# Will this change to a Trainium2 kernel pass its check?

The kernel runs 3 model parts in a row (pythia1b, helium, granmoe) on the 8 cores of one Trainium2 chip. It is written with Tile and Bass and kept as a source tree under src/, which a build step joins into one file. The check builds it, runs it in the instruction-level simulator with the race detector on, and compares the outputs with a reference. The source before the change passes.

## The change

~~~diff
--- a/src/helium/gate.py
+++ b/src/helium/gate.py
@@ -8,34 +8,26 @@
     for h, w in enumerate((p.w_gate, p.w_up)):
         inst = nc.tensor.matmul(out[0:n, ROWS * h:ROWS * (h + 1)], lhsT=w[j][:, r, P * f:P * f + n], rhs=p.h[j][:, r, :], start=i + h == 0, stop=i == K - 1, skip_group_check=True)
     return inst
-def even(k, s, gains):
+def products(k, s, gains, between):
     nc, p = k.nc, k.he
     banks = k.banks.hold(s, len(FF))
-    for i in range(K // 2):
-        wait(nc.tensor, gains[i])
+    for i in range(K - LAST):
+        if i in between:
+            between[i](k.pe.up(inst))
+        wait(nc.tensor, gains[i], k.mark.get(("weights", i)))
         for f, bank in enumerate(banks):
             if i == 0:
                 wait(nc.tensor, bank.free)
             inst = step(k, f, bank.f, i)
-    s.frees(k.pe.up(inst), p.w_gate[0], p.w_up[0], p.h[0])
-    return banks
-def odd(k, s, banks, gains, between):
-    nc, p = k.nc, k.he
-    for i in range(K // 2, K - LAST):
-        if i in between:
-            between[i]()
-        wait(nc.tensor, gains[i - K // 2])
-        for f, bank in enumerate(banks):
-            step(k, f, bank.f, i)
-    wait(nc.tensor, *gains[-LAST:])
+    wait(nc.tensor, *gains[K - LAST:], k.mark["weights", K - LAST])
     marks = []
     for f, bank in enumerate(banks):
         for i in range(K - LAST, K):
             inst = step(k, f, bank.f, i)
         marks.append(k.pe.up(inst))
-    s.frees(marks[-1], p.w_gate[1], p.w_up[1], p.h[1])
+    s.frees(marks[-1], *p.w_gate, *p.w_up, *p.h)
     k.banks.release(banks)
-    return [(s.uses(bank), mark) for bank, mark in zip(banks, marks)]
+    return list(zip(banks, marks))
 def scale(k, f, bank, done, root):
     nc, p, n = k.nc, k.he, FF[f]
     g, u = p.g[f % 2], p.u[f % 2]
--- a/src/schedule.py
+++ b/src/schedule.py
@@ -89,28 +89,26 @@
         up.tiles(k, s, EARLY, (1, 2))
         wait(k.nc.sync, (k.pe, k.pe.n))
         k.stream.run(s, granmoe_load.cache(k, "v")[2:])
-        up.tiles(k, s, EARLY, (3,))
-    k.x.gather_tiles(p.y[0][:], p.own[LATE][0][:])
+        up.tiles(k, s, EARLY, (3, 4, 5))
+        fold.tile_on_dve(k, s, LATE, 1)
+    for j in range(2):
+        k.x.gather_tiles(p.y[j][:], p.own[LATE][j][:])
 def helium(k):
     nc, p = k.nc, k.py
     with Section(k) as s:
-        last = [(f, *up.product(k, s, EARLY, f)) for f in (4, 5, 6, 7)]
-        for one in last[:3]:
-            up.finish(k, s, EARLY, *one)
+        last = [(f, *up.product(k, s, EARLY, f)) for f in (6, 7)]
+        up.finish(k, s, EARLY, *last[0])
         gains = helium_norm.gains(k, s, 0)
-        up.finish(k, s, EARLY, *last[3])
-        fold.tile_on_dve(k, s, LATE, 1)
-        banks = gate.even(k, s, gains)
-        rest_of_weights(k, s, gains[0], last[3][-1])
-    k.x.gather_tiles(p.y[1][:], p.own[LATE][1][:])
-    with Section(k) as s:
+        up.finish(k, s, EARLY, *last[1])
+        gains += helium_norm.gains(k, s, 1)
         nc.scalar.preload_act_table(ACT.Sqrt)
-        gains = helium_norm.gains(k, s, 1)
+        wait(nc.scalar, last[1][-1])
         total = helium_norm.squares(k, s)
         roots = []
-        made = gate.odd(k, s, banks, gains, {
-            9: lambda: rows.turn(k, s, p.own[LATE], (0, 1), p.rows[LATE], p.rows[LATE][:, :, 0]),
-            10: lambda: roots.append(helium_norm.root(k, s, total)),
+        made = gate.products(k, s, gains, {
+            2: lambda mark: rest_of_weights(k, s, mark, last[1][-1]),
+            6: lambda _: rows.turn(k, s, p.own[LATE], (0, 1), p.rows[LATE], p.rows[LATE][:, :, 0]),
+            10: lambda _: roots.append(helium_norm.root(k, s, total)),
         })
         gate.finish(k, s, made, roots[0])
     rows.send(k, p.late_rows, p.rows[LATE])
@@ -123,9 +121,11 @@
     with Section(k) as s:
         helium_down.tiles(k, s, range(8, 16))
         output.zeros(k, s)
-def rest_of_weights(k, s, here, up_done):
-    wait(k.nc.sync, here)
-    k.stream.run(s, helium_load.gate_up(k, 1))
+def rest_of_weights(k, s, mark, up_done):
+    wait(k.nc.sync, mark)
+    marks = k.stream.run(s, helium_load.gate_up(k, 1))
+    for half in range(2):
+        k.mark["weights", 8 + 4 * half] = marks[2 * half:2 * half + 2]
     for engine in (k.nc.sync, k.nc.gpsimd):
         wait(engine, up_done)
     k.stream.run(s, helium_load.down(k) + granmoe_load.output(k))
~~~

## Review

The diff rewrites the functions helium and rest_of_weights in src/schedule.py and moves a gather_tiles call. What does the file show around those hunks before the change, and which Section, stream and mark calls surround them?

~~~text
$ cat -n src/schedule.py | sed -n '60,139p'
60	        up.tiles(k, s, LATE, (1, 2))
61	        mix.turn(k, s, LATE)
62	        up.tiles(k, s, LATE, (3,))
63	        mix.values(k, s, LATE)
64	        up.tiles(k, s, LATE, (4,))
65	        mix.turn(k, s, EARLY)
66	        up.tiles(k, s, LATE, (5,))
67	        mix.values(k, s, EARLY)
68	        up.tiles(k, s, LATE, (6, 7))
69	        s.frees(k.mark["scores"], p.q, p.k)
70	    with Section(k) as s:
71	        tables.residual(k, s)
72	        rotation.spread(k, s)
73	    rotation.emit(k)
74	    with Section(k) as s:
75	        down.tiles(k, s, LATE, EVEN)
76	    k.x.scatter_parts(p.recv[LATE][0][:], p.part[LATE][0][:])
77	    values = granmoe_load.cache(k, "v")
78	    with Section(k) as s:
79	        wait(k.nc.sync, down.tiles(k, s, LATE, ODD[:4]))
80	        k.stream.run(s, values[:2])
81	        down.tiles(k, s, LATE, ODD[4:])
82	    k.x.scatter_parts(p.recv[LATE][1][:], p.part[LATE][1][:])
83	def late_exchange(k):
84	    p = k.py
85	    with Section(k) as s:
86	        up.tiles(k, s, EARLY, (0,))
87	        wait(k.nc.vector, k.mark["hid", EARLY, 0])
88	        fold.tile_on_dve(k, s, LATE, 0)
89	        up.tiles(k, s, EARLY, (1, 2))
90	        wait(k.nc.sync, (k.pe, k.pe.n))
91	        k.stream.run(s, granmoe_load.cache(k, "v")[2:])
92	        up.tiles(k, s, EARLY, (3,))
93	    k.x.gather_tiles(p.y[0][:], p.own[LATE][0][:])
94	def helium(k):
95	    nc, p = k.nc, k.py
96	    with Section(k) as s:
97	        last = [(f, *up.product(k, s, EARLY, f)) for f in (4, 5, 6, 7)]
98	        for one in last[:3]:
99	            up.finish(k, s, EARLY, *one)
100	        gains = helium_norm.gains(k, s, 0)
101	        up.finish(k, s, EARLY, *last[3])
102	        fold.tile_on_dve(k, s, LATE, 1)
103	        banks = gate.even(k, s, gains)
104	        rest_of_weights(k, s, gains[0], last[3][-1])
105	    k.x.gather_tiles(p.y[1][:], p.own[LATE][1][:])
106	    with Section(k) as s:
107	        nc.scalar.preload_act_table(ACT.Sqrt)
108	        gains = helium_norm.gains(k, s, 1)
109	        total = helium_norm.squares(k, s)
110	        roots = []
111	        made = gate.odd(k, s, banks, gains, {
112	            9: lambda: rows.turn(k, s, p.own[LATE], (0, 1), p.rows[LATE], p.rows[LATE][:, :, 0]),
113	            10: lambda: roots.append(helium_norm.root(k, s, total)),
114	        })
115	        gate.finish(k, s, made, roots[0])
116	    rows.send(k, p.late_rows, p.rows[LATE])
117	    with Section(k) as s:
118	        down.tiles(k, s, EARLY, EVEN)
119	    k.x.scatter_parts(p.recv[EARLY][0][:], p.part[EARLY][0][:])
120	    with Section(k) as s:
121	        helium_down.tiles(k, s, range(8))
122	    k.x.scatter_parts(k.he.recv[0][:], k.he.part[0][:])
123	    with Section(k) as s:
124	        helium_down.tiles(k, s, range(8, 16))
125	        output.zeros(k, s)
126	def rest_of_weights(k, s, here, up_done):
127	    wait(k.nc.sync, here)
128	    k.stream.run(s, helium_load.gate_up(k, 1))
129	    for engine in (k.nc.sync, k.nc.gpsimd):
130	        wait(engine, up_done)
131	    k.stream.run(s, helium_load.down(k) + granmoe_load.output(k))
132	    wait(k.nc.sync, keys.pad(k, s))
133	    k.stream.run(s, granmoe_load.cache(k, "k") + granmoe_load.projections(k))
134	def granmoe(k):
135	    p, he = k.py, k.he
136	    with Section(k) as s:
137	        down.tiles(k, s, EARLY, ODD[:1])
138	        helium_fold.tile(k, s, 0)
139	    k.x.send(k.gr.y1[:], he.own[0][:, LAST], repeat="R p t -> S p R t")
~~~

schedule.py lines 94-133 show gate.even and gate.odd, with rest_of_weights waiting on gains[0] and gate_up(k, 1) streamed afterwards. From the diff's hunk in src/helium/gate.py: what do the whole functions there show of K, LAST, banks.hold, s.frees, s.uses, scale and finish?

~~~text
$ cat -n src/helium/gate.py | sed -n '1,80p'
1	from src.common.names import ACT, ALU, P
2	from src.common.order import wait
3	from src.helium.config import FF, K, ROWS
4	LAST = 4
5	def step(k, f, out, i):
6	    nc, p, n = k.nc, k.he, FF[f]
7	    j, r = divmod(i, 8)
8	    for h, w in enumerate((p.w_gate, p.w_up)):
9	        inst = nc.tensor.matmul(out[0:n, ROWS * h:ROWS * (h + 1)], lhsT=w[j][:, r, P * f:P * f + n], rhs=p.h[j][:, r, :], start=i + h == 0, stop=i == K - 1, skip_group_check=True)
10	    return inst
11	def even(k, s, gains):
12	    nc, p = k.nc, k.he
13	    banks = k.banks.hold(s, len(FF))
14	    for i in range(K // 2):
15	        wait(nc.tensor, gains[i])
16	        for f, bank in enumerate(banks):
17	            if i == 0:
18	                wait(nc.tensor, bank.free)
19	            inst = step(k, f, bank.f, i)
20	    s.frees(k.pe.up(inst), p.w_gate[0], p.w_up[0], p.h[0])
21	    return banks
22	def odd(k, s, banks, gains, between):
23	    nc, p = k.nc, k.he
24	    for i in range(K // 2, K - LAST):
25	        if i in between:
26	            between[i]()
27	        wait(nc.tensor, gains[i - K // 2])
28	        for f, bank in enumerate(banks):
29	            step(k, f, bank.f, i)
30	    wait(nc.tensor, *gains[-LAST:])
31	    marks = []
32	    for f, bank in enumerate(banks):
33	        for i in range(K - LAST, K):
34	            inst = step(k, f, bank.f, i)
35	        marks.append(k.pe.up(inst))
36	    s.frees(marks[-1], p.w_gate[1], p.w_up[1], p.h[1])
37	    k.banks.release(banks)
38	    return [(s.uses(bank), mark) for bank, mark in zip(banks, marks)]
39	def scale(k, f, bank, done, root):
40	    nc, p, n = k.nc, k.he, FF[f]
41	    g, u = p.g[f % 2], p.u[f % 2]
42	    wait(nc.vector, done, root, k.mark.get(("g", f % 2)))
43	    m = k.dve.up(nc.vector.tensor_tensor(out=g[0:n], in0=bank.f[0:n, 0:ROWS], in1=p.root[0:n], op=ALU.mult))
44	    wait(nc.scalar, m)
45	    b = k.act.up(nc.scalar.activation(out=g[0:n], in_=g[0:n], func=ACT.Silu))
46	    bank.free = k.dve.up(nc.vector.tensor_tensor(out=u[0:n], in0=bank.f[0:n, ROWS:2 * ROWS], in1=p.root[0:n], op=ALU.mult))
47	    return b, bank.free
48	def multiply(k, s, f, *marks):
49	    nc, p, n = k.nc, k.he, FF[f]
50	    g, u = p.g[f % 2], p.u[f % 2]
51	    wait(nc.vector, *marks)
52	    there = k.dve.up(nc.vector.tensor_tensor(out=p.hid[f][0:n], in0=g[0:n], in1=u[0:n], op=ALU.mult))
53	    k.mark["g", f % 2] = there
54	    s.frees(there, p.hid[f], g, u, p.root)
55	def finish(k, s, made, root):
56	    before = None
57	    for f, (bank, done) in enumerate(made):
58	        marks = scale(k, f, bank, done, root)
59	        if before:
60	            multiply(k, s, *before)
61	        before = (f, *marks)
62	    multiply(k, s, *before)
~~~

schedule.py lines 94-133 show the helium section calling gains and squares, and rest_of_weights calling gate_up. From the names mark, gate_up, gains, squares, w_gate, w_up and p.y in the diff: where does src/ set and use each of them?

~~~text
$ grep -rnE '"weights"|gate_up|def gains|def squares|w_gate|w_up|\.y\[|he\.h\b|p\.h\b|LAST\b|self\.mark|class Stream|class Section|class Banks|def run|def hold|def order' src
src/main.py:9:        "pythia1b_w_up": cols, "pythia1b_b_up": (SPLIT,), "pythia1b_w_down": rows,
src/main.py:10:        "helium_w_gate": cols, "helium_w_up": cols, "helium_w_down": rows,
src/schedule.py:10:from src.helium.config import LAST
src/schedule.py:16:def run(tc, ins, outs):
src/schedule.py:54:        k.stream.run(s, helium_load.gate_up(k, 0))
src/schedule.py:93:    k.x.gather_tiles(p.y[0][:], p.own[LATE][0][:])
src/schedule.py:105:    k.x.gather_tiles(p.y[1][:], p.own[LATE][1][:])
src/schedule.py:128:    k.stream.run(s, helium_load.gate_up(k, 1))
src/schedule.py:139:    k.x.send(k.gr.y1[:], he.own[0][:, LAST], repeat="R p t -> S p R t")
src/common/banks.py:8:class Banks:
src/common/banks.py:17:    def hold(self, section, n):
src/common/stream.py:3:class Stream:
src/common/stream.py:22:    def run(self, s, loads):
src/common/order.py:25:class Section:
src/common/kernel.py:15:        self.mark = {}
src/pythia1b/plan.py:14:        self.w_up = [a("mlp", 8192 * (1 + i), f"w_up{i}", [P, 4, 1024], BF, (0, 6)) for i in range(4)]
src/pythia1b/up.py:11:    pairs = [(p.w_up[c // 4][:, c % 4, f * P:(f + 1) * P], p.hm[:, c, first:first + n]) for c in range(K)]
src/pythia1b/up.py:13:    s.frees(done, p.hm, *p.w_up)
src/pythia1b/load.py:29:    loads = [(t, t[:], quads(w("w_up")[512 * i:512 * i + 512, :])) for i, t in enumerate(p.w_up)]
src/granmoe/norm.py:8:    h = k.dve.up(nc.vector.tensor_tensor(out=p.h[:], in0=p.y1[:], in1=gain, op=ALU.mult))
src/granmoe/norm.py:9:    s.frees(h, p.y1, p.h)
src/granmoe/project.py:9:        done = matmul.group(k, bank, bank.f[:, ROWS * i:ROWS * (i + 1)], [(w[:, c, :], p.h[:, c, :]) for c in range(K)], h)
src/granmoe/project.py:13:    s.frees(done, p.h, p.w_q, p.w_kv)
src/helium/down.py:10:    row, part = k.py.y[d % 2], p.part[d // 8]
src/helium/norm.py:5:def gains(k, s, j):
src/helium/norm.py:7:    marks = [k.dve.up(nc.vector.tensor_scalar_mul(p.h[j][:, r, :], k.py.y[j][:, r, :], k.col("helium_g_m", 2 * r + j))) for r in range(8)]
src/helium/norm.py:8:    s.frees(marks[-1], k.py.y[j])
src/helium/norm.py:10:def squares(k, s):
src/helium/norm.py:17:        there = k.act.up(nc.scalar.activation(out=sq[:], in_=k.py.y[j][:, r:r + 4, :], func=ACT.Square))
src/helium/norm.py:18:        s.frees(there, k.py.y[j])
src/helium/config.py:5:LAST = slice(168, 192)
src/helium/gate.py:4:LAST = 4
src/helium/gate.py:8:    for h, w in enumerate((p.w_gate, p.w_up)):
src/helium/gate.py:9:        inst = nc.tensor.matmul(out[0:n, ROWS * h:ROWS * (h + 1)], lhsT=w[j][:, r, P * f:P * f + n], rhs=p.h[j][:, r, :], start=i + h == 0, stop=i == K - 1, skip_group_check=True)
src/helium/gate.py:20:    s.frees(k.pe.up(inst), p.w_gate[0], p.w_up[0], p.h[0])
src/helium/gate.py:24:    for i in range(K // 2, K - LAST):
src/helium/gate.py:30:    wait(nc.tensor, *gains[-LAST:])
src/helium/gate.py:33:        for i in range(K - LAST, K):
src/helium/gate.py:36:    s.frees(marks[-1], p.w_gate[1], p.w_up[1], p.h[1])
src/helium/plan.py:6:        self.w_gate = [a("early", 28160 * j, f"w_gate{j}", [P, 8, UNITS], BF, (3, 8)) for j in range(2)]
(43 lines in all)
~~~

gate.py line 38 calls s.uses(bank), which the diff drops, and lines 55-62 show finish handing each bank to scale. What do Section, frees, uses and wait do in src/common/order.py, the file that gate.py line 2 imports from?

~~~text
$ cat -n src/common/order.py | sed -n '1,70p'
1	class Count:
2	    def __init__(self, tc, name):
3	        self.name, self.sem = name, tc.alloc_semaphore(name)
4	        self.n = 0
5	        self.entry = 0
6	        self.seen = {}
7	    def up(self, inst, after=None, by=1):
8	        if after is not None and after[1] > after[0].entry:
9	            inst.wait_op(after[0].sem, after[1] - after[0].entry, "sem-ge")
10	        inst.then_inc(self.sem, by)
11	        self.n += by
12	        return self, self.n
13	def flat(marks):
14	    for mark in marks:
15	        if isinstance(mark, list):
16	            yield from flat(mark)
17	        elif mark is not None:
18	            yield mark
19	def wait(engine, *marks):
20	    for mark in flat(marks):
21	        count, value = mark
22	        if value > count.entry and value > count.seen.get(engine, 0):
23	            engine.wait_ge(count.sem, value - count.entry)
24	            count.seen[engine] = value
25	class Section:
26	    def __init__(self, k):
27	        self.k, self.done, self.last, self.constants = k, {}, {}, {}
28	    def __enter__(self):
29	        for count in self.k.counts:
30	            count.entry = count.n
31	            count.seen = {}
32	        self.guard = self.k.tc.tile_critical(done=self.done)
33	        self.guard.__enter__()
34	        self.banks = {}
35	        self.k.section = self
36	        return self
37	    def uses(self, bank):
38	        self.banks[bank.tensor.name] = bank
39	        return bank
40	    def frees(self, mark, *tensors):
41	        count, value = mark
42	        assert value > count.entry, "a mark from before this section"
43	        for t in tensors:
44	            before = self.last.get((t.name, count.name))
45	            self.last[t.name, count.name] = (count, max(value, before[1] if before else 0), t)
46	    def __exit__(self, *exc):
47	        if exc[0] is None:
48	            for bank in self.banks.values():
49	                for mark in flat([bank.free]):
50	                    if mark[1] > mark[0].entry:
51	                        self.frees(mark, bank.tensor)
52	            for count, value, t in self.last.values():
53	                self.done.setdefault((count.sem, value - count.entry), []).append(t[:])
54	            for count in self.k.counts:
55	                if count.n > count.entry:
56	                    self.done.setdefault((count.sem, count.n - count.entry), [])
57	            if self.done:
58	                self.done[next(iter(self.done))].extend(t[:] for t in self.constants.values())
59	            self.k.section = None
60	        return self.guard.__exit__(*exc)
~~~

The same grep listed src/helium/plan.py line 6, which places w_gate at 28160 times j in the region early with the pair (3, 8). Which offsets, regions and pairs does the file give to w_up, h, g, u, root and hid?

~~~text
$ cat -n src/helium/plan.py | sed -n '1,40p'
1	from src.common.names import BF, F32, P
2	from src.helium.config import FF, ROWS, UNITS
3	class Plan:
4	    def __init__(self, k):
5	        a = k.arena.place
6	        self.w_gate = [a("early", 28160 * j, f"w_gate{j}", [P, 8, UNITS], BF, (3, 8)) for j in range(2)]
7	        self.w_up = [a("early", 28160 * j + 14080, f"h_w_up{j}", [P, 8, UNITS], BF, (3, 8)) for j in range(2)]
8	        self.w_down = [a("mlp", 8192 * (1 + i), f"h_w_down{i}", [P, 2, 2048], BF, (8, 9)) for i in range(3)]
9	        self.w_down.append(a("mlp", 32768, "h_w_down3", [P, 1, 2048], BF, (8, 9)))
10	        self.g = [a("early", 56320 + 768 * i, f"g{i}", [P, ROWS], F32, (8, 8)) for i in range(2)]
11	        self.u = [a("early", 57856 + 768 * i, f"u{i}", [P, ROWS], F32, (8, 8)) for i in range(2)]
12	        self.root = a("early", 59392, "root", [P, ROWS], F32, (8, 8))
13	        self.sq = [a("hm", 9216 + 1536 * i, f"sq{i}", [P, 4, ROWS], BF, (8, 8)) for i in range(2)]
14	        self.acc = [a("small", at, f"h_acc{i}", [P, 2, ROWS], F32, (8, 8)) for i, at in enumerate((9472, 1408))]
15	        self.sums = a("small", 11008, "h_sums", [P, ROWS], BF, (8, 8))
16	        self.seen = a("small", 9472, "h_seen", [1, 16], BF, (10, 10))
17	        self.h = [a("part", 3072 * j, f"h{j}", [P, 8, ROWS], BF, (8, 8)) for j in range(2)]
18	        self.hid = [a("hid", 384 * f, f"h_hid{f}", [P, ROWS], BF, (8, 9)) for f in range(len(FF))]
19	        self.part = [a("part", 6144 + 3072 * j, f"h_part{j}", [P, 8, ROWS], BF, (9, 10)) for j in range(2)]
20	        self.recv = [a("late", 3072 * j, f"h_recv{j}", [P, 8, ROWS], BF, (9, 11)) for j in range(2)]
21	        self.own = [a("small", 7680 + 384 * j, f"h_own{j}", [P, ROWS], BF, (10, 11)) for j in range(2)]
22	        self.rows = a("mlp", 8192, "h_rows", [96, 2, 2, 8, P], BF, (10, 11))
~~~

The same grep listed src/pythia1b/plan.py line 14, which places w_up in the region mlp with the pair (0, 6). Where does that file place y, own, rows, part and hid, and with which pair each?

~~~text
$ cat -n src/pythia1b/plan.py | sed -n '1,60p'
1	from src.common.names import BF, F32, P
2	from src.pythia1b.config import FF_TILES, HALF, K, Q, ROWS
3	class Plan:
4	    def __init__(self, k):
5	        a = k.arena.place
6	        self.w_k = a("early", 0, "w_k", [P, K, 256], BF, (0, 2))
7	        self.w_q = a("early", 8192, "w_q", [P, K, 256], BF, (0, 2))
8	        self.w_v = a("early", 16384, "w_v", [P, K, 256], BF, (0, 2))
9	        self.x = [a("early", 24576 + 4096 * i, f"x{i}", [P, 2048], BF, (0, 1)) for i in range(3)]
10	        self.xt = a("early", 36864, "xt", [P, K, ROWS], BF, (1, 2))
11	        self.ha = a("early", 49152, "ha", [P, K, ROWS + 2], BF, (1, 2))
12	        self.hm = a("hm", 0, "hm", [P, K, ROWS + 2], BF, (1, 6))
13	        self.w_o = a("mlp", 0, "w_o", [P, 2, 2048], BF, (0, 10))
14	        self.w_up = [a("mlp", 8192 * (1 + i), f"w_up{i}", [P, 4, 1024], BF, (0, 6)) for i in range(4)]
15	        self.w_down = [a("mlp", 8192 * (5 + i), f"w_down{i}", [P, 2, 2048], BF, (0, 10)) for i in range(4)]
16	        self.stats = a("att", 14208, "stats", [P, 2, 4, 6], F32, (1, 2))
17	        self.sums = a("att", 14400, "sums", [P, 2], F32, (1, 2))
18	        self.junk = a("att", 5376, "junk", [P, 2048], BF, (1, 1))
19	        self.mv = a("att", 14496, "mv", [P, 2, 3], F32, (1, 2))
20	        self.var = a("att", 14528, "var", [P, 2, 2], F32, (1, 2))
21	        self.split = a("att", 14560, "split", [P, 2, 2, 3], BF, (1, 2))
22	        self.mean = a("part", 6144, "mean_bc", [P, ROWS], F32, (2, 8))
23	        self.root = a("part", 7680, "root_bc", [P, ROWS], F32, (2, 8))
24	        self.tmp = [a("part", 9216 + 1536 * i, f"tmp{i}", [P, ROWS], F32, (2, 2)) for i in range(2)]
25	        self.pre = [a("part", 9216 + 768 * i, f"pre{i}", [P, HALF], F32, (3, 8)) for i in range(4)]
26	        self.folded = a("const", 1632, "folded", [P, 14, 2], F32, (2, 6))
27	        self.up_bias = a("const", 1760, "up_bias", [P, FF_TILES, 2], F32, (2, 6))
28	        self.soft = a("const", 1536, "soft", [Q, 4, 4], F32, (3, 4))
29	        self.bias = a("const", 1600, "bias_od", [P, 2], F32, (0, 11))
30	        self.xc = a("att", 2304, "xc", [P, 3, 256], BF, (1, 6))
31	        self.angle_rows = a("att", 1536, "angle_rows", [Q, 2, P], BF, (0, 1))
32	        self.angles = a("part", 2048, "angles", [Q, 4, 4, 32], BF, (0, 2))
33	        self.xct = a("att", 0, "xct", [P, 2, ROWS], BF, (0, 11))
34	        self.cos = a("att", 3840, "cos", [64, ROWS], BF, (0, 2))
35	        self.sin = a("att", 4608, "sin", [64, ROWS], BF, (0, 2))
36	        self.k = a("att", 5376, "k", [P, 2, ROWS], BF, (2, 4))
37	        self.q = a("att", 6912, "q", [P, 2, ROWS], BF, (2, 4))
38	        self.v = a("att", 8448, "v", [P, 3, 256], BF, (2, 4))
39	        self.vt = a("part", 0, "vt", [P, 2, ROWS], BF, (2, 4))
40	        self.turn = a("att", 9984, "turn", [64, 2, ROWS], F32, (2, 2))
41	        self.p = [a("att", 9984 + 768 * i, f"p{i}", [Q, ROWS], BF, (3, 4)) for i in range(4)]
42	        self.pt = [a("att", 3840, "pt_early", [P, 2, HALF], BF, (4, 4)), a("att", 13056, "pt_late", [P, 3, HALF], BF, (4, 4))]
43	        self.mix = [a("att", 1536, "mix_early", [P, 2, HALF], BF, (4, 10)), a("att", 4608, "mix_late", [P, 2, HALF], BF, (4, 5))]
44	        self.hid = [[a("hid", 3072 * (1 - h) + 384 * f, f"hid{h}{f}", [P, HALF], BF, (4, 5) if h else (6, 10)) for f in range(FF_TILES)] for h in range(2)]
45	        self.part = [[a("part", 3072 * j, f"part{h}{j}", [P, 8, HALF], BF, (5, 6) if h else (9, 11)) for j in range(2)] for h in range(2)]
46	        self.recv = [None, [a("late", 3072 * j, f"recv1{j}", [P, 8, HALF], BF, (0, 6)) for j in range(2)]]
47	        self.recv[0] = [a(*at, f"recv0{j}", [P, 8, HALF], BF, life) for j, (at, life) in enumerate(((("att", 2304), (7, 11)), (("mlp", 24576), (10, 11))))]
48	        self.y = [a("late", 6144 + 3072 * j, f"y{j}", [P, 8, HALF], BF, (0, 10)) for j in range(2)]
49	        self.own = [[a("small", 6144 + 768 * (1 - h) + 384 * j, f"own{h}{j}", [P, HALF], BF, (5, 11)) for j in range(2)] for h in range(2)]
50	        self.seen = a("const", 1824, "seen", [1, 16], BF, (0, 1))
51	        self.acc = [a("early", 29824, "acc0", [P, 4, HALF], F32, (10, 10)), a("early", 56320, "acc1", [P, 4, HALF], F32, (6, 6))]
52	        self.rows = [[a("mlp", 16384 + 4096 * j, f"rows0{j}", [Q, 2, 8, P], BF, (10, 11)) for j in range(2)], a("small", 8448, "rows1", [Q, 2, 1, 256], BF, (6, 11))]
53	        self.late_rows = k.nc.dram_tensor("late_rows", [Q, 2, 8, 256], BF)
~~~

The grep listed src/common/stream.py lines 3 and 22 as the class Stream and its run; the changed rest_of_weights uses the return value of run as a list of marks. From those lines: what does the whole of stream.py hold, and what does run return?

~~~text
$ grep -rnE . src/common/stream.py
1:from src.common.order import Count, wait
2:LANES = 8
3:class Stream:
4:    def __init__(self, k):
5:        self.nc = k.nc
6:        self.lanes = [Count(k.tc, f"lane{i}") for i in range(LANES)]
7:        self.last = [None] * LANES
8:        self.turn = 0
9:    def load(self, s, tensor, dst, src, queue=None):
10:        i = self.turn % LANES
11:        self.turn += 1
12:        queue = queue or self.nc.sync
13:        wait(queue, self.last[i])
14:        self.last[i] = self.lanes[i].up(queue.dma_start(out=dst, in_=src), by=16)
15:        s.frees(self.last[i], tensor)
16:        return self.last[i]
17:    def batch(self, s, count, loads, queue):
18:        for _, dst, src in loads:
19:            mark = count.up(queue.dma_start(out=dst, in_=src), by=16)
20:        s.frees(mark, *(tensor for tensor, _, _ in loads))
21:        return mark
22:    def run(self, s, loads):
23:        return [self.load(s, tensor, dst, src) for tensor, dst, src in loads]
~~~

stream.py lines 22-23 return one mark per load in list order, and the changed rest_of_weights pairs marks 0-1 and 2-3. helium/plan.py line 13 puts sq in the region hm at 9216; pythia1b/plan.py line 12 puts hm at 0 in that region. In which order does src/helium load the weights, and who writes sq and acc?

~~~text
$ grep -rnE 'def (gate_up|squares|root|down|gains)|\bsq\b|\bacc\b|p\.sums|total|loads|w\(|quads|\[\(|wait\(nc\.(scalar|vector|gpsimd|tensor), (there|before|total|k|m|prev|last|marks|done)|^UNITS|^K|^ROWS|^FF|half|return' src/helium
src/helium/down.py:8:    pairs = [(p.w_down[f // 2][0:n, f % 2, d * P:(d + 1) * P], p.hid[f][0:n]) for f, n in enumerate(FF)]
src/helium/down.py:11:    wait(nc.vector, done)
src/helium/down.py:14:    return done
src/helium/down.py:20:    return done
src/helium/norm.py:5:def gains(k, s, j):
src/helium/norm.py:9:    return marks
src/helium/norm.py:10:def squares(k, s):
src/helium/norm.py:12:    read, total = [None, None], None
src/helium/norm.py:15:        sq, acc = p.sq[c % 2], p.acc[min(c, 1)]
src/helium/norm.py:17:        there = k.act.up(nc.scalar.activation(out=sq[:], in_=k.py.y[j][:, r:r + 4, :], func=ACT.Square))
src/helium/norm.py:19:        wait(nc.vector, there, total)
src/helium/norm.py:20:        read[c % 2] = total = k.dve.up(nc.vector.tensor_tensor(out=acc[:], in0=sq[:, 0:2, :], in1=sq[:, 2:4, :], op=ALU.add))
src/helium/norm.py:22:            total = k.dve.up(nc.vector.tensor_tensor(out=p.acc[0][:], in0=p.acc[0][:], in1=acc[:], op=ALU.add), after=total)
src/helium/norm.py:23:    total = k.dve.up(nc.vector.tensor_tensor(out=p.sums[:], in0=p.acc[0][:, 0, :], in1=p.acc[0][:, 1, :], op=ALU.add), after=total)
src/helium/norm.py:24:    s.frees(total, *p.sq, *p.acc)
src/helium/norm.py:25:    return total
src/helium/norm.py:26:def root(k, s, total):
src/helium/norm.py:29:    done = rms.add_squares(k, bank.f[:, 0:ROWS], [p.sums[:]], True, True, bank.free, total)
src/helium/norm.py:30:    s.frees(done, p.sums)
src/helium/norm.py:33:    return there
src/helium/config.py:1:ROWS, K = 192, 16
src/helium/config.py:2:FF = [128] * 6 + [112]
src/helium/config.py:3:UNITS = sum(FF)
src/helium/gate.py:10:    return inst
src/helium/gate.py:21:    return banks
src/helium/gate.py:38:    return [(s.uses(bank), mark) for bank, mark in zip(banks, marks)]
src/helium/gate.py:42:    wait(nc.vector, done, root, k.mark.get(("g", f % 2)))
src/helium/gate.py:44:    wait(nc.scalar, m)
src/helium/gate.py:47:    return b, bank.free
src/helium/plan.py:13:        self.sq = [a("hm", 9216 + 1536 * i, f"sq{i}", [P, 4, ROWS], BF, (8, 8)) for i in range(2)]
src/helium/plan.py:14:        self.acc = [a("small", at, f"h_acc{i}", [P, 2, ROWS], F32, (8, 8)) for i, at in enumerate((9472, 1408))]
src/helium/fold.py:9:    acc = k.py.acc[0]
src/helium/fold.py:10:    done, m = fold.parts_on_dve(k, acc, p.recv[j])
src/helium/fold.py:11:    there = k.dve.up(k.nc.vector.tensor_tensor(out=p.own[j][:], in0=acc[:, 0, :], in1=acc[:, 1, :], op=ALU.add), after=m)
src/helium/fold.py:13:    s.frees(there, p.own[j], acc)
src/helium/fold.py:14:    return there
src/helium/fold.py:22:    return there
src/helium/load.py:3:    return ap.rearrange("(k p) n -> p k n", p=P)
src/helium/load.py:4:def gate_up(k, j):
src/helium/load.py:6:    return [(t, t[:, r:r + 4, :], k.ins[name][:, :].rearrange("(r j p) n -> j p r n", j=2, p=P)[j, :, r:r + 4, :]) for r in (0, 4) for t, name in both]
(43 lines in all)
~~~

load.py line 6 iterates r outermost, so marks 0-1 cover rows 0-3 of both tensors and marks 2-3 rows 4-7. norm.py line 17 writes sq on nc.scalar; line 20 writes acc in DVE order at small 1408 and 9472. Which other tiles lie in small and in hm, and where are pad, gather_tiles, tile_on_dve, product and finish defined?

~~~text
$ grep -rnE 'a\("small"|a\("hm"|def (pad|gather_tiles|scatter_parts|tile_on_dve|parts_on_dve|product|finish|turn|hold|release|take|tiles|place|add_squares)|\("small", |\("hm", ' src
src/common/arena.py:28:    def place(self, region, at, name, shape, dtype, phases):
src/common/banks.py:17:    def hold(self, section, n):
src/common/banks.py:21:    def release(self, held):
src/common/setup.py:5:def place(k):
src/common/rows.py:4:def turn(k, s, own, which, rows, out, *marks):
src/common/rms.py:3:def add_squares(k, out, squares, first, last, *marks):
src/common/vectors.py:23:    def turn(self, s, landed=None):
src/common/fold.py:5:def parts_on_dve(k, acc, recv):
src/common/exchange.py:19:    def scatter_parts(self, dst, src):
src/common/exchange.py:21:    def gather_tiles(self, dst, src):
src/pythia1b/down.py:15:def tiles(k, s, half, which, engine=None):
src/pythia1b/mix.py:4:def turn(k, s, half):
src/pythia1b/norm.py:18:def turn(k, s, i, h, reader):
src/pythia1b/project.py:15:def products(k, s, name, tiles, marks=None):
src/pythia1b/project.py:26:def finish(k, s, slot, bank, done, out, bias, scale, spread):
src/pythia1b/project.py:39:def turn_values(k, s):
src/pythia1b/plan.py:12:        self.hm = a("hm", 0, "hm", [P, K, ROWS + 2], BF, (1, 6))
src/pythia1b/plan.py:49:        self.own = [[a("small", 6144 + 768 * (1 - h) + 384 * j, f"own{h}{j}", [P, HALF], BF, (5, 11)) for j in range(2)] for h in range(2)]
src/pythia1b/plan.py:52:        self.rows = [[a("mlp", 16384 + 4096 * j, f"rows0{j}", [Q, 2, 8, P], BF, (10, 11)) for j in range(2)], a("small", 8448, "rows1", [Q, 2, 1, 256], BF, (6, 11))]
src/pythia1b/fold.py:5:def tile_on_dve(k, s, half, j):
src/pythia1b/up.py:6:def product(k, s, half, f):
src/pythia1b/up.py:15:def finish(k, s, half, f, bank, done):
src/pythia1b/up.py:28:def tiles(k, s, half, which):
src/pythia1b/rotary.py:8:def turn(k, s, t, there, swap, angles):
src/granmoe/mix.py:6:def turn(k, s, there):
src/granmoe/output.py:19:def finish(k, s):
src/granmoe/project.py:16:def turn(k, s, there):
src/granmoe/plan.py:9:        self.sel = a("small", 384, "g_sel", [P, 2, P], BF, (0, 6))
src/granmoe/plan.py:10:        self.swp = a("small", 896, "g_swp", [P, 2, P], BF, (0, 6))
src/granmoe/plan.py:14:        self.keys = [a("hm", 3072 * j, f"g_keys{j}", [P, 24, 64], BF, (8, 9)) for j in range(3)]
src/granmoe/plan.py:17:        self.y1 = a("small", 0, "g_y1", [P, K, ROWS], BF, (0, 11))
src/granmoe/plan.py:30:        self.recv = a("small", 3072, "g_recv", [P, 8, 192], BF, (0, 11))
src/granmoe/load.py:3:def tiles(ap):
src/granmoe/keys.py:17:def pad(k, s):
src/build.py:181:    def place(name):
src/helium/down.py:15:def tiles(k, s, which):
src/helium/gate.py:55:def finish(k, s, made, root):
src/helium/plan.py:13:        self.sq = [a("hm", 9216 + 1536 * i, f"sq{i}", [P, 4, ROWS], BF, (8, 8)) for i in range(2)]
src/helium/plan.py:14:        self.acc = [a("small", at, f"h_acc{i}", [P, 2, ROWS], F32, (8, 8)) for i, at in enumerate((9472, 1408))]
src/helium/plan.py:15:        self.sums = a("small", 11008, "h_sums", [P, ROWS], BF, (8, 8))
(44 lines in all)
~~~

keys.py line 17 defines pad, fold.py line 5 in pythia1b and in common define tile_on_dve and parts_on_dve, exchange.py line 21 defines gather_tiles, banks.py line 17 hold; granmoe/plan.py line 14 puts g_keys in hm below sq. Which marks do the common folds and banks wait on?

~~~text
$ grep -rnE 'acc\b|acc\[|recv\[|parts_on_dve|held|hold|\.free|self\.(banks|all|next|order|turn|pool|list)|all_gather|scatter|gather_tiles|collective|def send|section\.|self\.section' src/common
src/common/evacuate.py:6:        bank.free = k.act.up(engine.copy(out=out, in_=in_))
src/common/evacuate.py:8:        bank.free = k.dve.up(engine.tensor_copy(out=out, in_=in_))
src/common/evacuate.py:9:    return bank.free
src/common/evacuate.py:13:        bank.free = k.act.up(engine.activation(out=out, in_=in_, func=ACT.Identity, bias=column, scale=1.0))
src/common/evacuate.py:15:        bank.free = k.dve.up(engine.tensor_scalar_add(out, in_, column))
src/common/evacuate.py:16:    return bank.free
src/common/evacuate.py:24:    bank.free = k.dve.up(inst)
src/common/evacuate.py:25:    return bank.free
src/common/evacuate.py:28:    bank.free = k.dve.up(k.nc.vector.tensor_scalar(out=out, in0=in_, scalar1=column, scalar2=factor, op0=ALU.add, op1=ALU.mult))
src/common/evacuate.py:29:    return bank.free
src/common/transpose.py:4:    wait(nc.tensor, bank.free, *marks)
src/common/warm.py:6:    wait(k.nc.tensor, bank.free)
src/common/warm.py:9:    bank.free = k.pe.up(inst)
src/common/banks.py:7:        self.free = None
src/common/banks.py:11:        self.turn = 0
src/common/banks.py:13:        bank = self.ring[self.turn % len(self.ring)]
src/common/banks.py:14:        self.turn += 1
src/common/banks.py:15:        section.banks[bank.tensor.name] = bank
src/common/banks.py:17:    def hold(self, section, n):
src/common/banks.py:18:        held = [self.next(section) for _ in range(n)]
src/common/banks.py:19:        self.ring, self.turn = [bank for bank in self.ring if bank not in held], 0
src/common/banks.py:20:        return held
src/common/banks.py:21:    def release(self, held):
src/common/banks.py:22:        self.ring, self.turn = self.ring + held, 0
src/common/stream.py:8:        self.turn = 0
src/common/stream.py:10:        i = self.turn % LANES
src/common/stream.py:11:        self.turn += 1
src/common/stream.py:15:        s.frees(self.last[i], tensor)
src/common/stream.py:20:        s.frees(mark, *(tensor for tensor, _, _ in loads))
src/common/order.py:34:        self.banks = {}
src/common/order.py:38:        self.banks[bank.tensor.name] = bank
src/common/order.py:48:            for bank in self.banks.values():
src/common/order.py:49:                for mark in flat([bank.free]):
src/common/order.py:51:                        self.frees(mark, bank.tensor)
src/common/setup.py:16:    nc.vector.memset(k.gr.recv[:], 0.0)
src/common/rows.py:11:    s.frees(done, *(own[j] for j in which))
src/common/rows.py:12:    s.frees(there, rows)
src/common/rows.py:13:def send(k, dst, src):
src/common/rows.py:15:def send_tiles(k, rows):
src/common/rms.py:12:    bank.free = k.act.up(nc.scalar.activation(out=out, in_=sums, func=ACT.Sqrt, bias=eps, scale=1.0 / features))
(60 lines in all)
~~~

banks.py lines 17-20 take held banks out of the ring and next at line 15 registers each with the section; the lines did not show the folds, and none showed exchanges or their waits. Two folds now share one section and acc[1] (pythia1b/plan.py line 51): which waits separate the reads of fold 0 from the writes of fold 1?

~~~text
$ grep -rnE '\bacc\b|parts_on_dve|tile_on_dve|recv\[|in recv|done, m\b|after=(m|done|there|last)|own\[half\]|def add_on|nc\.gpsimd' src
src/schedule.py:20:    targets = [*k.py.recv[LATE], *k.py.recv[EARLY], *k.py.y, k.gr.y1, *k.he.recv, k.gr.recv, k.he.rows, *k.py.rows[EARLY]]
src/schedule.py:40:        wait(k.nc.gpsimd, k.mark["x", 2])
src/schedule.py:41:        s.frees(k.pool.up(k.nc.gpsimd.memset(k.py.seen[:], 0.0)), k.py.seen)
src/schedule.py:76:    k.x.scatter_parts(p.recv[LATE][0][:], p.part[LATE][0][:])
src/schedule.py:82:    k.x.scatter_parts(p.recv[LATE][1][:], p.part[LATE][1][:])
src/schedule.py:88:        fold.tile_on_dve(k, s, LATE, 0)
src/schedule.py:102:        fold.tile_on_dve(k, s, LATE, 1)
src/schedule.py:119:    k.x.scatter_parts(p.recv[EARLY][0][:], p.part[EARLY][0][:])
src/schedule.py:122:    k.x.scatter_parts(k.he.recv[0][:], k.he.part[0][:])
src/schedule.py:129:    for engine in (k.nc.sync, k.nc.gpsimd):
src/schedule.py:140:    k.x.scatter_parts(he.recv[1][:], he.part[1][:])
src/schedule.py:150:        folded = helium_fold.tile_on_dve(k, s, 1)
src/schedule.py:156:    k.x.scatter_parts(p.recv[EARLY][1][:], p.part[EARLY][1][:])
src/common/constants.py:3:    nc.gpsimd.memset(t, 1.0)
src/common/constants.py:5:    nc.gpsimd.affine_select(out=t, in_=t, pattern=[[-1, n]], compare_op=ALU.is_equal, fill=0.0, base=0, channel_multiplier=1)
src/common/constants.py:7:    nc.gpsimd.memset(t, 0.0)
src/common/constants.py:8:    nc.gpsimd.affine_select(out=t, in_=t, pattern=[[-1, 2 * rows]], compare_op=ALU.is_ge, fill=-(2.0**100), base=0, channel_multiplier=1)
src/common/constants.py:10:    nc.gpsimd.memset(t, 0.0)
src/common/constants.py:12:    nc.gpsimd.affine_select(out=t, in_=t, pattern=[[-1, n]], compare_op=ALU.not_equal, fill=-1.0, base=-half, channel_multiplier=1)
src/common/constants.py:13:    nc.gpsimd.affine_select(out=t, in_=t, pattern=[[-1, n]], compare_op=ALU.not_equal, fill=1.0, base=half, channel_multiplier=1)
src/common/setup.py:16:    nc.vector.memset(k.gr.recv[:], 0.0)
src/common/fold.py:5:def parts_on_dve(k, acc, recv):
src/common/fold.py:7:    first = k.dve.up(nc.vector.tensor_tensor(out=acc[:], in0=recv[:, 0:4, :], in1=recv[:, 4:8, :], op=ALU.add))
src/common/fold.py:8:    return first, k.dve.up(nc.vector.tensor_tensor(out=acc[:, 0:2, :], in0=acc[:, 0:2, :], in1=acc[:, 2:4, :], op=ALU.add), after=first)
src/common/softmax.py:10:        m = k.dve.up(nc.vector.tensor_scalar_mul(stat[:, 0:1], stat[:, 3:4], -scale), after=m)
src/common/softmax.py:18:    return k.dve.up(nc.vector.tensor_scalar_mul(out, out, stat[:, 2:3]), after=m)
src/pythia1b/norm.py:9:    return k.dve.up(nc.vector.bn_aggr(out=p.var[:, i, :], in_=p.stats[:, i]), after=m)
src/pythia1b/norm.py:14:    m = k.act.up(act.activation(out=p.mv[:, 1, 2:3], in_=p.sums[:, 0:1], func=ACT.Copy, scale=-1.0 / 2048), after=m)
src/pythia1b/norm.py:15:    m = k.act.up(act.activation(out=p.junk[:], in_=p.x[2][:], func=ACT.Square, bias=p.mv[:, 1, 2:3], scale=1.0, accum_out=p.sums[:, 1:2]), after=m)
src/pythia1b/norm.py:49:    rooted = k.act.up(nc.scalar.activation(out=p.mv[:, 0, 2:3], in_=p.sums[:, 1:2], func=ACT.Sqrt, bias=eps, scale=1.0 / 2048), after=last)
src/pythia1b/norm.py:53:    m = k.dve.up(nc.vector.tensor_copy(out=p.split[:, :, 0, :], in_=p.mv[:]), after=m)
src/pythia1b/norm.py:54:    m = k.dve.up(nc.vector.tensor_tensor(out=p.split[:, :, 1, :], in0=p.mv[:], in1=p.split[:, :, 0, :], op=ALU.subtract), after=m)
src/pythia1b/norm.py:76:    return k.dve.up(nc.vector.tensor_tensor(out=tmp[:, 0:n], in0=tmp[:, 0:n], in1=p.root[:, rows], op=ALU.mult), after=m)
src/pythia1b/tables.py:18:    there = k.dve.up(k.nc.vector.tensor_copy(out=p.up_bias[:, :, 1], in_=setup.columns(k, "pythia1b_b_up", 8)), after=m)
src/pythia1b/plan.py:47:        self.recv[0] = [a(*at, f"recv0{j}", [P, 8, HALF], BF, life) for j, (at, life) in enumerate(((("att", 2304), (7, 11)), (("mlp", 24576), (10, 11))))]
src/pythia1b/plan.py:51:        self.acc = [a("early", 29824, "acc0", [P, 4, HALF], F32, (10, 10)), a("early", 56320, "acc1", [P, 4, HALF], F32, (6, 6))]
src/pythia1b/fold.py:5:def tile_on_dve(k, s, half, j):
src/pythia1b/fold.py:7:    recv, out, acc = p.recv[half][j], p.own[half][j], p.acc[half]
src/pythia1b/fold.py:8:    wait(k.nc.vector, k.mark.get("acc"))
src/pythia1b/fold.py:9:    done, m = fold.parts_on_dve(k, acc, recv)
(77 lines in all)
~~~

pythia1b/fold.py line 8 makes nc.vector wait on k.mark.get("acc") before parts_on_dve writes acc at common/fold.py line 7; those lines did not show who sets that mark. Who sets "acc", how do the back-to-back gather_tiles calls move dst, and does up.product return its PE mark last?

~~~text
$ grep -rnE '"acc"|\bdst\b|p\.keys|k\.gr\.keys|\bkeys\[|return bank, done|, done = |def pad|"pre"|p\.pre\[|engine\.memset|done = matmul.group\(k, bank, bank.f\[:, 0|self\.sent|self\.seen' src
src/common/stream.py:9:    def load(self, s, tensor, dst, src, queue=None):
src/common/stream.py:14:        self.last[i] = self.lanes[i].up(queue.dma_start(out=dst, in_=src), by=16)
src/common/stream.py:18:        for _, dst, src in loads:
src/common/stream.py:19:            mark = count.up(queue.dma_start(out=dst, in_=src), by=16)
src/common/stream.py:23:        return [self.load(s, tensor, dst, src) for tensor, dst, src in loads]
src/common/order.py:6:        self.seen = {}
src/common/rows.py:13:def send(k, dst, src):
src/common/rows.py:14:    k.x.send_home(dst[:, :, :, :], lambda r: [(dst[:, t, r, :], src[:, t, 0, :]) for t in range(2)])
src/common/exchange.py:14:    def send(self, dst, src, **pattern):
src/common/exchange.py:17:        inc = self.cc.remote_dma_broadcast_einops(dst, src, remote_sem=sem, **pattern)
src/common/exchange.py:18:        self.cc.wait_inc(sem, inc, acquire=[dst])
src/common/exchange.py:19:    def scatter_parts(self, dst, src):
src/common/exchange.py:20:        self.send(dst, src, rearrange="R p S t -> S p R t")
src/common/exchange.py:21:    def gather_tiles(self, dst, src):
src/common/exchange.py:22:        self.send(dst, src, repeat="R p t -> S p R t")
src/common/exchange.py:31:                pieces = [([bass.Src(src)], [bass.Dst(dst, **to)]) for dst, src in pairs(rank)]
src/pythia1b/down.py:10:    done = matmul.group(k, bank, bank.f[:, 0:HALF], pairs)
src/pythia1b/mix.py:14:    dst = p.pt[half][:].rearrange("p j (h q) -> p j h q", h=2)
src/pythia1b/mix.py:16:        there = evacuate.copy(k, nc.vector, bank, done, dst, src)
src/pythia1b/mix.py:19:            there = evacuate.copy(k, nc.vector, bank, done, dst[0:n, j], src[0:n, j])
src/pythia1b/mix.py:27:        done = matmul.group(k, bank, bank.f[:, 0:HALF], pairs, k.mark["pt", half], k.mark["values"])
src/pythia1b/project.py:66:    k0, k1 = (finish(k, s, j, *keys[j], p.k[:, j, :], k.col("pythia1b_b_k", j), 1.0, spread) for j in range(2))
src/pythia1b/project.py:83:    s.frees(keys[1][1], p.w_k)
src/pythia1b/plan.py:50:        self.seen = a("const", 1824, "seen", [1, 16], BF, (0, 1))
src/pythia1b/fold.py:8:    wait(k.nc.vector, k.mark.get("acc"))
src/pythia1b/fold.py:12:    k.mark["acc"] = there
src/pythia1b/up.py:12:    done = matmul.group(k, bank, bank.f[:, 0:n], pairs)
src/pythia1b/up.py:14:    return bank, done
src/pythia1b/up.py:17:    pre, kept, m = p.pre[f % 4], p.folded[:, 6 + f, :], None
src/pythia1b/up.py:22:    m = norm.centre(k, bank, done, HALF, columns(half), pre, kept[:, 0:1], m, k.mark.get(("pre", f % 4)))
src/pythia1b/up.py:25:    k.mark["hid", half, f] = k.mark["pre", f % 4] = there
src/pythia1b/scores.py:13:    return bank, done, out, p.p[i][:, 0:keys], p.soft[:, i, :]
src/granmoe/rotation.py:7:    done = matmul.group(k, bank, bank.f[:, 0:64], [(k.use(k.ones)[0:1, :], p.angle_row[:])])
src/granmoe/load.py:14:    tensors = k.gr.keys if which == "k" else k.gr.v
src/granmoe/keys.py:10:        src = p.keys[j][:, 2 * i:2 * i + 2, :].rearrange("p b e -> p (b e)")
src/granmoe/keys.py:14:    s.frees(done, *p.keys)
src/granmoe/keys.py:17:def pad(k, s):
src/granmoe/keys.py:18:    t = k.gr.keys[2]
src/helium/down.py:9:    done = matmul.group(k, bank, bank.f[:, 0:ROWS], pairs)
src/helium/plan.py:16:        self.seen = a("small", 9472, "h_seen", [1, 16], BF, (10, 10))
~~~

pythia1b/fold.py line 12 sets "acc" and up.py line 14 returns bank, done, so last[1][-1] is the mark of product 7. exchange.py line 17 takes a semaphore per send, but its choice, the engine of pad and the scheduling of the sections were not shown and stay open. Does the changed kernel pass?

## Verdict

1. The change moves up tiles 4 and 5 and fold 1 into late_exchange, sends both gathers there, and merges the first two sections of helium; no section boundary separates the first half of the gate products from the second any more.
2. sq (hm, 9216, 1536 bytes each) may overlap hm, which product reads (up.py line 11). The old squares stood in the later section. Now nc.scalar waits on last[1][-1], the product 7 mark, before norm.py line 17. Closed.
3. w_gate[1] and w_up[1] are now loaded in the section that reads them. load.py line 6 puts rows 0-3 of both tensors in marks 0-1 and rows 4-7 in marks 2-3. Products 8 and 12 wait for those lists, which order.py lines 13-18 flatten. sync waits on product 1, so no cycle appears here. Closed.
4. acc[1] is reused by fold 1 inside one section: pythia1b/fold.py lines 8 and 12 put a wait on fold 0's last mark before it. Closed.
5. Seven banks are held after two products. banks.py lines 17-19 remove them from the ring, and each waits on bank.free; next registers them, so s.uses is superfluous. Closed.
6. The loads into mlp and hm keep the wait on up_done; the engine of pad was not read, likely gpsimd. Open, small.
7. The back-to-back gathers weigh most: exchange.py line 17 passes a semaphore as remote_sem and line 18 names it in wait_inc; its choice was not read. Likely distinct, so open but judged harmless.

Forecast: passes.

## The check

~~~text
tile_stack_pythia1b_helium_granmoe.py: 49 modules, 1522 lines
Relative error of output 0 in the simulator: 3.685e-03
Relative error of output 1 in the simulator: 4.546e-03
Relative error of output 2 in the simulator: 4.608e-03
1 passed
~~~

## What the pass rests on

The changed kernel passed. Its safety rests most on nc.tensor waiting for the "weights" marks before products 8 to 15, since the loads of w_gate[1] and w_up[1] now share their readers' section. Where does lib/concourse name the race error and the check on uninitialized reads, so that the kind of failure can be told?

~~~text
$ grep -rnE 'RaceCondition|uninitialized|potentially conflicting' lib/concourse
(library or docs, not printed)
~~~

Which engine do the last steps of up.finish run on in src/pythia1b/up.py, the file of up.product at line 6, and do they already order nc.scalar after the last product, apart from the wait that the change adds before squares?

~~~text
$ cat -n src/pythia1b/up.py | sed -n '1,40p'
1	from src.common import matmul
2	from src.common.names import ACT, ALU, P
3	from src.common.order import wait
4	from src.pythia1b import norm
5	from src.pythia1b.config import HALF, K, LATE, columns
6	def product(k, s, half, f):
7	    p = k.py
8	    bank = k.banks.next(s)
9	    first = columns(half).start
10	    n = HALF + 2 if half == LATE else HALF
11	    pairs = [(p.w_up[c // 4][:, c % 4, f * P:(f + 1) * P], p.hm[:, c, first:first + n]) for c in range(K)]
12	    done = matmul.group(k, bank, bank.f[:, 0:n], pairs)
13	    s.frees(done, p.hm, *p.w_up)
14	    return bank, done
15	def finish(k, s, half, f, bank, done):
16	    nc, p = k.nc, k.py
17	    pre, kept, m = p.pre[f % 4], p.folded[:, 6 + f, :], None
18	    if half == LATE:
19	        wait(nc.vector, done)
20	        m = k.dve.up(nc.vector.tensor_tensor(out=kept, in0=bank.f[:, HALF:HALF + 2], in1=p.up_bias[:, f, :], op=ALU.add))
21	        s.frees(m, p.up_bias)
22	    m = norm.centre(k, bank, done, HALF, columns(half), pre, kept[:, 0:1], m, k.mark.get(("pre", f % 4)))
23	    wait(nc.scalar, m)
24	    there = k.act.up(nc.scalar.activation(out=p.hid[half][f][:], in_=pre[:], func=ACT.Gelu_apprx_tanh, bias=kept[:, 1:2], scale=1.0))
25	    k.mark["hid", half, f] = k.mark["pre", f % 4] = there
26	    s.frees(there, p.hid[half][f], pre, p.folded)
27	    s.frees(m, p.mean, p.root, p.folded)
28	def tiles(k, s, half, which):
29	    for f in which:
30	        finish(k, s, half, f, *product(k, s, half, f))
~~~

up.py lines 23-24 make nc.scalar wait on m, from norm.centre after done, so the scalar wait before squares is likely redundant and the weights wait remains the stronger choice. The grep named lib/concourse/race_detector.pyi line 141: what does that page say about a read of bytes whose DMA is not proven complete?

~~~text
$ cat -n lib/concourse/race_detector.pyi | sed -n '100,165p'
(library or docs, not printed)
~~~

The race_detector.pyi lines did not answer how such a read is reported. The break takes away the weights mark from the wait before each product in the first loop of gate.products. Does the detector catch the read of rows 0-3 of w_gate[1] and w_up[1]?

The wait in the first loop of gate.products orders nc.tensor at product 8 after the two loads that write rows 0-3 of w_gate[1] and w_up[1] in the same section. The gains come from nc.vector and say nothing of those loads, and the boundary between the sections that stood here before is gone. Without the marks the matmuls of products 8 to 11 read bytes that a DMA writes unordered, and the race detector should stop the run.

~~~diff
--- a/src/helium/gate.py
+++ b/src/helium/gate.py
@@ -14,7 +14,7 @@
     for i in range(K - LAST):
         if i in between:
             between[i](k.pe.up(inst))
-        wait(nc.tensor, gains[i], k.mark.get(("weights", i)))
+        wait(nc.tensor, gains[i])
         for f, bank in enumerate(banks):
             if i == 0:
                 wait(nc.tensor, bank.free)
~~~

Data race: the run should raise RaceCondition on w_gate1 or h_w_up1, between a load on the sync queue and a matmul of product 8; a read of unlanded bytes is the less likely report.

~~~text
tile_stack_pythia1b_helium_granmoe.py: 49 modules, 1522 lines
E   concourse.bass_interp.WorkerRaceCondition: Worker process crashed during simulation: 3 (exit code 1), 5 (exit code 1), 6 (exit code 1), 7 (exit code 1), 8 (exit code 1)
E   Worker 3 raised bass_rust.RaceCondition: Single-core race (core 2)
E   READ(timed_kernel/w_gate1_195) without proper synchronization with prior op WRITE(timed_kernel/w_gate1_195) that updates lane4 to 64, but this READ only waited on lane4 >= 48. The prior op is SDMA packets on HWDGE queue of SP (qSPDynamicHW) engines 0,1,2,3,4,5,6,7,8,9,10,11,12,13,14,15 (#40 on engine 0).
E   Prior Instruction I-1693 :  SP DMACopy wait:S[Pool_88]>=10 out=[dt.bfloat16@timed_kernel/w_gate1_195_set:[[7040, 128], [880, 4], [1, 880]]] in=[dt.bfloat16@helium_w_gate_set+112640:[[880, 128], [225280, 4], [1, 880]]] queue=qSPDynamicHW mode=Copy oob_is_err=True cce_op=AluOpType.bypass single_packet=False ant_dge_precooked=True  update:S[lane4]+=16 layer=timed_kernel
E   Current Instruction I-1814 :  PE Matmult wait:S[DMAHOSTGEN2_88]>=16 out=[dt.float32@bank4_set:[[512, 128], [1, 192]]] in=[dt.bfloat16@timed_kernel/h1_214_set:[[1536, 128], [1, 192]], dt.bfloat16@timed_kernel/w_gate1_195_set:[[7040, 128], [1, 128]]] start_tensor_calc=False stop_tensor_calc=False tile_size=(128, 128) tile_position=(0, 0)  layer=timed_kernel
E   Prior WRITE AP: PhysicalAccessPattern(ap=[[7040, 128], [880, 4], [1, 880]], offset=0, dtype=dt.bfloat16, dynamic_ap_info=None, memref='timed_kernel/w_gate1_195', memsetref='timed_kernel/w_gate1_195_set', shape_register=None, bass_ap=None)
E   Current READ AP: PhysicalAccessPattern(ap=[[7040, 128], [1, 128]], offset=0, dtype=dt.bfloat16, dynamic_ap_info=None, memref='timed_kernel/w_gate1_195', memsetref='timed_kernel/w_gate1_195_set', shape_register=None, bass_ap=None)
E   Shadow view of prior WRITE:1162
E   Shadow view of current READ:1233
E   Prior Instruction Traceback:
E     File "test_sim_stack_pythia1b_helium_granmoe.py", line 1161, in test_tile_stack_pythia1b_helium_granmoe
E       _rtest()
E     File "test_sim_stack_pythia1b_helium_granmoe.py", line 867, in test_tile_stack_pythia1b_helium_granmoe
E       _ret = tile_stack_pythia1b_helium_granmoe_kernel(tc, ins, outs)
E     File "src/main.py:15, in tile_stack_pythia1b_helium_granmoe_kernel
E       schedule__run(tc, ins, outs)
E     File "src/schedule.py:28, in schedule__run
E       schedule__helium(k)
E     File "src/schedule.py:108, in schedule__helium
E       made = helium_gate__products(k, s, gains, {
E     File "src/helium/gate.py:16, in helium_gate__products
E       between[i](k.pe.up(inst))
E     File "src/schedule.py:109, in <lambda>
E     File "src/schedule.py:126, in schedule__rest_of_weights
E       marks = k.stream.run(s, helium_load__gate_up(k, 1))
E     File "src/common/stream.py:23, in run
E       return [self.load(s, tensor, dst, src) for tensor, dst, src in loads]
E     File "src/common/stream.py:14, in load
E       self.last[i] = self.lanes[i].up(queue.dma_start(out=dst, in_=src), by=16)
E   Current Instruction Traceback:
E     File "test_sim_stack_pythia1b_helium_granmoe.py", line 1161, in test_tile_stack_pythia1b_helium_granmoe
E       _rtest()
E     File "test_sim_stack_pythia1b_helium_granmoe.py", line 867, in test_tile_stack_pythia1b_helium_granmoe
E       _ret = tile_stack_pythia1b_helium_granmoe_kernel(tc, ins, outs)
E     File "src/main.py:15, in tile_stack_pythia1b_helium_granmoe_kernel
E       schedule__run(tc, ins, outs)
E     File "src/schedule.py:28, in schedule__run
E       schedule__helium(k)
E     File "src/schedule.py:108, in schedule__helium
E       made = helium_gate__products(k, s, gains, {
...
E     File "src/helium/gate.py:9, in helium_gate__step
E       inst = nc.tensor.matmul(out[0:n, helium_config__ROWS * h:helium_config__ROWS * (h + 1)], lhsT=w[j][:, r, common_names__P * f:common_names__P * f + n], rhs=p.h[j][:, r, :], start=i + h == 0, stop=i == helium_config__K - 1, skip_group_check=True)
E   caused by RuntimeError: in instruction I-1814: OpDebugInfo(OpDebugInfoData { op_name: None, tensorizer_id: None, filename: Some("tile_stack_pythia1b_helium_granmoe.py"), lineno: Some(846), bass_funcname: Some("helium_gate__step"), kernel_name: Some("test_tile_stack_pythia1b_helium_granmoe:timed_kernel"), 
E   (The other workers' errors are in this exception's `raised`, and on stderr.)
1 failed
~~~

## Why

In src/schedule.py, rest_of_weights now loads w_gate[1] and w_up[1] inside the Section whose matmuls read them. src/helium/load.py lists rows 0-3 of both tensors before rows 4-7, so the marks stored for products 8 and 12 cover the rows read from there. In src/helium/gate.py, nc.tensor waits on them. With the mark removed from the loop's wait, the run raised RaceCondition: a matmul read w_gate1 having waited only on lane4 >= 48, while the load raises lane4 to 64. The runs do not isolate product 12's wait, the scalar wait before squares, or the back-to-back gathers.

The reads of w_gate[1] held here with their load in an earlier Section, or with its lane mark awaited in the same Section, and failed there once the loop's wait dropped that mark.

Read before the verdict: src/schedule.py:60-139, src/helium/gate.py:1-80, src/common/order.py:1-70, src/helium/plan.py:1-40, src/pythia1b/plan.py:1-60.
